# Will this change to a Trainium2 kernel pass its check?

The kernel runs 3 model parts in a row (f5, fnetb, gmlpl) on the 8 cores of one Trainium2 chip. It is written with Tile and Bass and kept as a source tree under src/, which a build step joins into one file. The check builds it, runs it in the instruction-level simulator with the race detector on, and compares the outputs with a reference. The source before the change passes.

## The change

~~~diff
--- a/src/f5/layer.py
+++ b/src/f5/layer.py
@@ -13,7 +13,7 @@
     return setter
 LOADS = [
     ("start", "mod", modulation.load), *C.X.entries("f5_x")[:1], ("start", "rope", rope.load),
-    *C.WMOD.entries("f5_w_mod"), ("x1", "lag", lag(3)), *C.X.entries("f5_x")[1:], ("x1", "qkv", qkv.load), ("x1", "lag", lag(None)),
+    *C.WMOD.entries("f5_w_mod"), ("x1", "lag", lag(5)), *C.X.entries("f5_x")[1:], ("x1", "qkv", qkv.load), ("x1", "lag", lag(None)),
     *C.WO.entries("f5_w_o"), *C.WUP.entries("f5_w_up"), ("f5_front", "own", rows), *C.WDOWN.entries("f5_w_down"),
 ]
 def head(env, ex):
@@ -52,7 +52,7 @@
     got["early"] = ex.scatter("got_early", next(mixed)[:])
     gates = {g.name: [modulation.spread(env, both, g, m, name, i) for i, (m, name) in enumerate(((2, "gate_a"), (5, "gate_f")))]
              for g in (C.LATE, C.EARLY)}
-    warm(env, 6)
+    warm(env, 8)
     late = block.run(env, C.LATE, got["late"], w["own"]["late"], gates["late"], columns, w, (0, 1, 2, 3), 5)
     early = block.run(env, C.EARLY, got["early"], w["own"]["early"], gates["early"], columns, w, (4, 5, 6, 6), 0)
     next(late)
--- a/src/fnetb/config.py
+++ b/src/fnetb/config.py
@@ -8,7 +8,7 @@
 SHARDS = {"fnetb_w_m1up": (None, EIGHT), "fnetb_b_m1up": (EIGHT,), "fnetb_w_m1down": (EIGHT, None)}
 COS_D = Blocks("cd", 6, D, 3, "f5_att", "fn1_mix")
 SIN_D = Blocks("sd", 6, D, 3, "f5_att", "fn1_mix")
-WUP0 = Blocks("wup0", 6, HID, 1, ["f5_att"] * 3 + ["f5_out"] * 3, "fn0_ffn")
+WUP0 = Blocks("wup0", 6, HID, 1, "f5_out", "fn0_ffn")
 WDOWN0 = Blocks("wdown0", 24, D, 4, ["f5_norm"] * 3 + ["f5_early"] * 3, "fn0_ffn")
 WUP1 = Blocks("wup1", 6, MINE, 6, "fn0_mix", "gm_mix")
 WDOWN1 = Blocks("wdown1", 3, D, 3, "fn0_mix", "gm_mix")
--- a/src/gmlpl/layer.py
+++ b/src/gmlpl/layer.py
@@ -1,4 +1,5 @@
 from src.common import split
+from src.common.warm import warm
 from src.gmlpl import enter, leave, spatial, tables
 LOADS = [
     ("fn0_mix", "gm_in", tables.input_weights), ("fn1_mix", "gm_norm", tables.norm_rows),
@@ -17,6 +18,7 @@
     gateT = split.inner_turned(env, hT, wgate, 8, bgate, (1, 2, 3), "gateT")
     yield
     env.enter("gm_mix")
+    warm(env, 4)
     zT = spatial.run(env, side, got, gateT, *w["pos"], g_s, b_s)
     got = leave.send(env, ex, zT, w["gm_out"][0])
     yield
--- a/src/gmlpl/spatial.py
+++ b/src/gmlpl/spatial.py
@@ -1,4 +1,5 @@
 from src.common import norms
+from src.common.warm import warm
 from src.common.env import ACT, ALU, F32
 from src.gmlpl import config as C
 def side_columns(env, ex, hT, wside, b):
@@ -21,6 +22,7 @@
     nc, k = env.nc, env.consts
     ps = env.ps("side_back", 6, (128, 8, 2, 6))
     nc.tensor.transpose(ps[:].rearrange("p r q s -> p (r q s)"), got[:], k.ident_f[0:96, 0:96])
+    warm(env, 8, 7)
     every = env.sb("side_ev", [128, 2, 8, 6], F32)
     nc.vector.tensor_copy(every[:].rearrange("p q r s -> p r q s"), ps[:])
     mv = env.sb("side_mv", [128, 2, 2], F32)
--- a/src/schedule.py
+++ b/src/schedule.py
@@ -26,7 +26,7 @@
                 warm(env, 4)
                 every, own = fnetb.first(env, ex, every, late)
                 f5.store_late(env, y0)
-                warm(env, 12)
+                warm(env, 24)
             with round_of(env, {**f5_config.REST_BUFFERS, **fnetb_config.LAST_BUFFERS, **gmlpl_config.BUFFERS}) as ex:
                 rows = fnetb.second_mixing(env, every, own)
                 tail(env, ex, rows, late, early)
@@ -35,7 +35,7 @@
     hot, cold = fnetb.last(env, ex, 1, x1, (0, 1, 2, 3, 4)), fnetb.last(env, ex, 0, x1, (5, 6, 0, 1, 5))
     next(hot)
     next(cold)
-    warm(env, 12)
+    warm(env, 18)
     next(hot)
     next(hot)
     env.w["pos"] = gmlpl_tables.token_weights(env, *env.w["gm_pos"])
@@ -44,16 +44,17 @@
     gm = gmlpl.run(env, ex, y1)
     next(gm)
     next(cold)
+    warm(env, 10)
     f5.send_rest(ex, late, early)
     next(gm)
     next(hot, None)
     next(gm)
     f5.store_rest(env, ex)
-    warm(env, 4)
+    warm(env, 6)
     next(gm)
     next(cold)
     next(cold, None)
-    warm(env, 4)
+    warm(env, 8)
     for g in (1, 0):
         fnetb.store_set(env, ex, g)
     next(gm, None)
~~~

## Review

The diff raises several warm counts, adds warm calls in src/gmlpl/layer.py and src/gmlpl/spatial.py, moves all of WUP0 to f5_out and changes lag(3) to lag(5). Where is warm defined, who calls it with which arguments, and where are Blocks and lag defined?

~~~text
$ grep -rnE 'warm|Blocks\b|lag\(|\"lag\"|WUP0|wup0' src
src/gmlpl/config.py:4:from src.common.stream import Blocks
src/gmlpl/config.py:8:WSIDE = Blocks("wside", 8, MINE, 8, "fn0_mix", "gm_in")
src/gmlpl/config.py:9:WGATE = Blocks("wgate", 8, MINE, 8, "fn0_mix", "gm_in")
src/gmlpl/config.py:10:WOUT = Blocks("wout", 3, D, 3, "fn0_mix", "gm_out")
src/gmlpl/enter.py:2:from src.common.warm import warm
src/gmlpl/enter.py:15:    warm(env, 2)
src/schedule.py:6:from src.common.warm import warm
src/schedule.py:26:                warm(env, 4)
src/schedule.py:29:                warm(env, 12)
src/schedule.py:38:    warm(env, 12)
src/schedule.py:52:    warm(env, 4)
src/schedule.py:56:    warm(env, 4)
src/common/warm.py:2:def warm(env, n, bank=BANK, size=512):
src/common/warm.py:4:        ps, zeros = env.ps("warm", bank), env.consts.zeros
src/common/stream.py:45:class Blocks:
src/common/norms.py:2:from src.common.warm import warm
src/common/norms.py:3:def stats(env, src, groups, tag, ps_bank, keep_warm=0):
src/common/norms.py:11:    warm(env, keep_warm)
src/fnetb/mixing.py:2:from src.common.warm import warm
src/fnetb/mixing.py:21:    warm(env, 3)
src/fnetb/ffn_first.py:2:from src.common.warm import warm
src/fnetb/ffn_first.py:9:    warm(env, 2, 3)
src/fnetb/config.py:4:from src.common.stream import Blocks
src/fnetb/config.py:9:COS_D = Blocks("cd", 6, D, 3, "f5_att", "fn1_mix")
src/fnetb/config.py:10:SIN_D = Blocks("sd", 6, D, 3, "f5_att", "fn1_mix")
src/fnetb/config.py:11:WUP0 = Blocks("wup0", 6, HID, 1, ["f5_att"] * 3 + ["f5_out"] * 3, "fn0_ffn")
src/fnetb/config.py:12:WDOWN0 = Blocks("wdown0", 24, D, 4, ["f5_norm"] * 3 + ["f5_early"] * 3, "fn0_ffn")
src/fnetb/config.py:13:WUP1 = Blocks("wup1", 6, MINE, 6, "fn0_mix", "gm_mix")
src/fnetb/config.py:14:WDOWN1 = Blocks("wdown1", 3, D, 3, "fn0_mix", "gm_mix")
src/fnetb/config.py:15:WEIGHTS = [COS_D, SIN_D, WUP0, WDOWN0, WUP1, WDOWN1]
src/fnetb/layer.py:6:    *C.WUP0.entries("fnetb_w_m0up"), ("f5_norm", "aff0", lambda env: tables.affine(env, 0)),
src/fnetb/layer.py:17:    return ffn_first.run(env, ex, x1, w["wup0"], w["wdown0"], *w["b0"], w["aff0"])
src/f5/config.py:4:from src.common.stream import Blocks
src/f5/config.py:20:WMOD = Blocks("wmod", 8, 768, 2, "x0", "f5_mod")
src/f5/config.py:21:X = Blocks("x", 6, D, 1, ["start", "start", "x1", "x1", "x1", "x1"], "f5_qkv")
src/f5/config.py:22:WO = Blocks("wo", 8, D, 4, "f5_mod", "f5_out")
src/f5/config.py:23:WUP = Blocks("wup", 8, HID, 2, "f5_mod", "f5_early")
src/f5/config.py:24:WDOWN = Blocks("wdown", 16, D, 4, "f5_front", "f5_early")
src/f5/layer.py:2:from src.common.warm import warm
src/f5/layer.py:10:def lag(n):
(50 lines in all)
~~~

Blocks is in src/common/stream.py line 45, and WUP0 carries a list of starting marks in src/fnetb/config.py line 11. How does Blocks turn its first and last mark into loads and placed memory, and what does the file do with the order of the loads?

~~~text
$ cat -n src/common/stream.py | sed -n '1,75p'
1	from concourse import mybir
2	RING = 24
3	BIAS_ROWS = {
4	    "bup0": (0, 0, 3072), "bout": (0, 3072, 1024), "bup": (32, 0, 2048), "bo": (32, 2048, 1024), "bdown": (32, 3072, 1024),
5	    "bdown0": (64, 0, 768), "b1up": (64, 768, 384), "b1down": (64, 1152, 768), "bside": (64, 1920, 384), "bgate": (64, 2304, 384),
6	}
7	BIAS_BYTES = 8192
8	class Stream:
9	    def __init__(self, env):
10	        self.env = env
11	        self.sems = [env.tc.alloc_semaphore(f"stream{i}") for i in range(RING)]
12	        self.n, self.gate, self.sent, self.lag = 0, None, [], None
13	    def load(self, tile, pieces, engine=None):
14	        if engine is self.env.nc.gpsimd:
15	            for dst, src in pieces:
16	                engine.dma_start(dst, src)
17	            return
18	        sem, gate, self.gate = self.sems[self.n % RING], self.gate, None
19	        total = 16 * len(pieces) + sum(n for s, n, _ in self.sent if s is sem)
20	        behind = self.sent[-self.lag] if self.lag and engine is None else None
21	        self.sent.append((sem, 16 * len(pieces), total))
22	        self.n += 1
23	        with self.env.tc.tile_critical(name=f"load{self.n}", done={(sem, 16 * len(pieces)): [tile[:]]}) as section:
24	            if gate is not None:
25	                info = mybir.DependencyInfo(mybir.DependencyClass.Sync, mybir.DependencyReason.DATA)
26	                self.env.tc.add_manual_dep(section, gate.ins.name, info, reason="the exchange has the DMA engines first")
27	            if behind is not None:
28	                self.env.nc.sync.wait_ge(behind[0], behind[2])
29	            for dst, src in pieces:
30	                (engine or self.env.nc.sync).dma_start(dst, src).then_inc(sem, 16)
31	    def hold(self, ins):
32	        self.gate = ins
33	    def row(self, name, src):
34	        line, at, width = BIAS_ROWS[name]
35	        view = self.env.bias_rows[line:line + 1, at:at + width]
36	        self.env.nc.sync.dma_start(view, src.rearrange("(a n) -> a n", a=1))
37	        return Row(view, self.env.consts.ones[line:line + 1, :])
38	class Row:
39	    def __init__(self, view, ones):
40	        self.view, self._ones = view, ones
41	    def __call__(self, col, width):
42	        return self.view[:, col:col + width]
43	    def ones(self, n):
44	        return self._ones[:, 0:n]
45	class Blocks:
46	    def __init__(self, name, n_k, width, step, first, last):
47	        self.name, self.n_k, self.width, self.step, self.last = name, n_k, width, step, last
48	        n = n_k // step
49	        self.first = [first] * n if isinstance(first, str) else first
50	        self.tiles = [None] * n
51	    def plan(self):
52	        return [(f"{self.name}.{i}", 2 * self.step * self.width, first, self.last) for i, first in enumerate(self.first)]
53	    def entries(self, key, engine=None):
54	        stages = list(dict.fromkeys(self.first))
55	        return [(stage, self.name, lambda env, stage=stage: self.load(env, env.ins[key], stage, engine)) for stage in stages]
56	    def load(self, env, src, stage=None, engine=None):
57	        for i, first in enumerate(self.first):
58	            if stage in (None, first):
59	                lo, tile = 128 * self.step * i, env.sb(f"{self.name}.{i}", [128, self.step, self.width])
60	                rows = src[lo:lo + 128 * self.step, :].rearrange("(k p) n -> p k n", p=128)
61	                env.stream.load(tile, [(tile[:], rows)], engine and getattr(env.nc, engine))
62	                self.tiles[i] = tile
63	        return self
64	    def __call__(self, k, col, width):
65	        return self.tiles[k // self.step][:, k % self.step, col:col + width]
66	def packed_row(env, name, key, groups, width):
67	    t = env.sb(name, [128, width])
68	    env.stream.load(t, [(t[:], env.ins[key].rearrange("(g a n) -> g a n", g=groups, a=1).to_broadcast([groups, 128 // groups, width]))])
69	    return t
~~~

Stream.load takes semaphore n % 24 in issue order and waits with lag on self.sent[-lag]; Blocks.plan gives each tile a first and a last stage. Who consumes plan and the LOADS lists, and who calls hold or load elsewhere?

~~~text
$ grep -rnE '\.plan\(|\.lag|\.hold\(|stream\.load|\.row\(|LOADS|def enter|\.enter\(|class Arena|def sb|def ps|STAGES|packed_row|add_manual_dep' src
src/gmlpl/config.py:23:] + norms.plan("ln_in", 4, "fn1_ffn", "gm_in")
src/gmlpl/config.py:25:    PLAN += _w.plan()
src/gmlpl/layer.py:3:LOADS = [
src/gmlpl/layer.py:13:    env.enter("gm_in")
src/gmlpl/layer.py:19:    env.enter("gm_mix")
src/gmlpl/tables.py:3:from src.common.stream import packed_row
src/gmlpl/tables.py:9:        out += [w.load(env, ins["gmlpl_w_in0"][:, cols]), env.stream.row(row, ins["gmlpl_b_in0"][cols])]
src/gmlpl/tables.py:12:    return C.WOUT.load(env, env.ins["gmlpl_w_out0"]), env.stream.row("bout", env.ins["gmlpl_b_out0"])
src/gmlpl/tables.py:15:    env.stream.load(w, [(w[:], env.ins["gmlpl_w_pos0"].rearrange("(p q) s -> p q s", q=2))])
src/gmlpl/tables.py:17:    env.stream.load(b, [(b[:], env.ins["gmlpl_b_pos0"].rearrange("(p q) a -> a q p", q=2))])
src/gmlpl/tables.py:31:    g_in = packed_row(env, "g_in", "gmlpl_g_a0", 4, 256)
src/gmlpl/tables.py:32:    b_in = packed_row(env, "b_in", "gmlpl_b_a0", 4, 256)
src/gmlpl/tables.py:33:    return g_in, b_in, packed_row(env, "g_s", "gmlpl_g_s0", 1, C.MINE), packed_row(env, "b_s", "gmlpl_b_s0", 1, C.MINE)
src/schedule.py:10:STAGES = ["start", "x0", "x1", "f5_mod", "f5_front", "f5_qkv", "f5_att", "f5_out", "f5_norm", "f5_ffn", "f5_early",
src/schedule.py:16:        env = Env(tc, ins, outs, Arena(sbuf, psum, plan, STAGES, LIMIT))
src/schedule.py:18:        env.loads = f5.LOADS + [("f5_out", "late consts", lambda env: env.consts.late(env))] + fnetb.LOADS + gmlpl.LOADS
src/schedule.py:23:                    env.enter(stage)
src/schedule.py:34:    env.enter("fn1_ffn")
src/common/arena.py:29:class Arena:
src/common/stream.py:12:        self.n, self.gate, self.sent, self.lag = 0, None, [], None
src/common/stream.py:20:        behind = self.sent[-self.lag] if self.lag and engine is None else None
src/common/stream.py:26:                self.env.tc.add_manual_dep(section, gate.ins.name, info, reason="the exchange has the DMA engines first")
src/common/stream.py:61:                env.stream.load(tile, [(tile[:], rows)], engine and getattr(env.nc, engine))
src/common/stream.py:66:def packed_row(env, name, key, groups, width):
src/common/stream.py:68:    env.stream.load(t, [(t[:], env.ins[key].rearrange("(g a n) -> g a n", g=groups, a=1).to_broadcast([groups, 128 // groups, width]))])
src/common/consts.py:27:        env.stream.load(full, [(full[:], nc.inline_tensor(picks(), name="picks")[:, :])], nc.scalar)
src/common/consts.py:47:        env.stream.load(full, [(full[:], env.nc.inline_tensor(m.reshape(128, 64), name="fold_picks")[:, :])])
src/common/env.py:10:    def enter(self, stage):
src/common/env.py:14:    def sb(self, name, shape, dtype=BF):
src/common/env.py:18:    def ps(self, name, bank, shape=(128, 512), dtype=F32):
src/fnetb/mixing.py:14:    env.stream.hold(landed)
src/fnetb/mixing.py:16:        env.enter(stage)
src/fnetb/config.py:24:    PLAN += norms.plan(f"ln_a{_s}", G, _m, _m)
src/fnetb/config.py:28:PLAN += norms.plan("ln_b0", G, "fn0_ffn", "fn0_ffn") + ffn.plan("fn0", 1536, "fn0_ffn", "fn0_ffn")
src/fnetb/config.py:32:             (f"y1_g{_g}", 384, _a, "end"), (f"y1_all{_g}", 3072, "fn1_mix", "end")] + norms.plan(f"ln_b1{_g}", 4, _a, _b)
src/fnetb/config.py:34:    PLAN += _w.plan()
src/fnetb/layer.py:3:    return [env.stream.row(name, env.ins[key]) for name, key in pairs]
src/fnetb/layer.py:4:LOADS = [
src/fnetb/layer.py:16:    env.enter("fn0_ffn")
src/fnetb/tables.py:3:from src.common.stream import packed_row
(62 lines in all)
~~~

Stages are listed in src/schedule.py line 10, an Arena is built there from the plan with a LIMIT, and src/fnetb/mixing.py line 14 holds the next load. How does src/common/arena.py place SBUF tiles and PSUM banks by stage, and when does it refuse or reuse them?

~~~text
$ cat -n src/common/arena.py | sed -n '1,70p'
1	import random
2	from concourse import mybir
3	ALIGN = 32
4	BANK = 2048
5	def fit(plan, stages, order):
6	    placed, out = [], {}
7	    for i in order:
8	        name, size, first, last = plan[i]
9	        a, b = stages.index(first), stages.index(last)
10	        size, at = -(-size // ALIGN) * ALIGN, 0
11	        for lo, hi, x, y in sorted(placed):
12	            if x <= b and a <= y and lo < at + size and at < hi:
13	                at = hi
14	        placed.append((at, at + size, a, b))
15	        out[name] = at
16	    return out, max(hi for _, hi, _, _ in placed)
17	def solve(plan, stages, limit):
18	    assert len({e[0] for e in plan}) == len(plan), "two entries share a name"
19	    assert all(stages.index(a) <= stages.index(b) for _, _, a, b in plan), "an entry ends before it starts"
20	    for seed in range(200):
21	        rnd = random.Random(seed)
22	        weight = [e[1] * (1 + (0.5 * rnd.random() if seed else 0)) for e in plan]
23	        out, end = fit(plan, stages, sorted(range(len(plan)), key=lambda i: -weight[i]))
24	        if end <= limit:
25	            return out
26	    raise AssertionError(f"no fit within {limit}; bytes per stage: {peaks(plan, stages)}")
27	def peaks(plan, stages):
28	    return {s: sum(size for _, size, a, b in plan if stages.index(a) <= i <= stages.index(b)) for i, s in enumerate(stages)}
29	class Arena:
30	    def __init__(self, sbuf, psum, plan, stages, limit):
31	        self.sbuf, self.psum = sbuf, psum
32	        self.offsets = solve(plan, stages, limit)
33	        self.sizes = {name: size for name, size, _, _ in plan}
34	    def tile(self, name, shape, dtype):
35	        words = 1
36	        for n in shape[1:]:
37	            words *= n
38	        size = words * mybir.dt.size(dtype)
39	        assert size <= self.sizes[name], f"{name}: {size} bytes, {self.sizes[name]} planned"
40	        return self.sbuf.tile(shape, dtype, name=name, offset=self.offsets[name])
41	    def bank(self, name, first, shape=(128, 512), dtype=mybir.dt.float32):
42	        return self.psum.tile(list(shape), dtype, name=name, offset=first * BANK)
~~~

src/schedule.py holds the STAGES list, LIMIT and three hunks of the diff. What is the stage order, which limit applies, and where do env.enter calls and the raised warm calls stand?

~~~text
$ cat -n src/schedule.py | sed -n '1,64p'
1	from src.common import consts
2	from src.common.arena import Arena
3	from src.common.env import Env
4	from src.common.exchange import round_of
5	from src.common.stream import Stream
6	from src.common.warm import warm
7	from src.f5 import config as f5_config, layer as f5
8	from src.fnetb import config as fnetb_config, layer as fnetb
9	from src.gmlpl import config as gmlpl_config, layer as gmlpl, tables as gmlpl_tables
10	STAGES = ["start", "x0", "x1", "f5_mod", "f5_front", "f5_qkv", "f5_att", "f5_out", "f5_norm", "f5_ffn", "f5_early",
11	          "fn0_mix", "fn0_ffn", "fn1_mix", "fn1_ffn", "fn1_early", "gm_in", "gm_mix", "gm_out", "end"]
12	LIMIT = 212800
13	def run(tc, ins, outs):
14	    plan = consts.PLAN + f5_config.PLAN + fnetb_config.PLAN + gmlpl_config.PLAN
15	    with tc.sbuf_pool(name="sbuf", bufs=1) as sbuf, tc.psum_pool(name="psum", bufs=1) as psum:
16	        env = Env(tc, ins, outs, Arena(sbuf, psum, plan, STAGES, LIMIT))
17	        env.stream = Stream(env)
18	        env.loads = f5.LOADS + [("f5_out", "late consts", lambda env: env.consts.late(env))] + fnetb.LOADS + gmlpl.LOADS
19	        with tc.manual_schedule():
20	            with round_of(env, {**f5_config.BUFFERS, **fnetb_config.FIRST_BUFFERS}) as ex:
21	                env.consts = consts.Consts(env)
22	                for stage in ("start", "x0", "x1"):
23	                    env.enter(stage)
24	                every, late, early = f5.run(env, ex)
25	                y0 = every
26	                warm(env, 4)
27	                every, own = fnetb.first(env, ex, every, late)
28	                f5.store_late(env, y0)
29	                warm(env, 12)
30	            with round_of(env, {**f5_config.REST_BUFFERS, **fnetb_config.LAST_BUFFERS, **gmlpl_config.BUFFERS}) as ex:
31	                rows = fnetb.second_mixing(env, every, own)
32	                tail(env, ex, rows, late, early)
33	def tail(env, ex, x1, late, early):
34	    env.enter("fn1_ffn")
35	    hot, cold = fnetb.last(env, ex, 1, x1, (0, 1, 2, 3, 4)), fnetb.last(env, ex, 0, x1, (5, 6, 0, 1, 5))
36	    next(hot)
37	    next(cold)
38	    warm(env, 12)
39	    next(hot)
40	    next(hot)
41	    env.w["pos"] = gmlpl_tables.token_weights(env, *env.w["gm_pos"])
42	    next(cold)
43	    y1 = next(hot)
44	    gm = gmlpl.run(env, ex, y1)
45	    next(gm)
46	    next(cold)
47	    f5.send_rest(ex, late, early)
48	    next(gm)
49	    next(hot, None)
50	    next(gm)
51	    f5.store_rest(env, ex)
52	    warm(env, 4)
53	    next(gm)
54	    next(cold)
55	    next(cold, None)
56	    warm(env, 4)
57	    for g in (1, 0):
58	        fnetb.store_set(env, ex, g)
59	    next(gm, None)
~~~

Arena reuses bytes for entries whose stage spans do not meet, and PSUM tiles go straight to bank offsets with no plan. src/f5/layer.py carries two hunks. What do lag, the LOADS order, block.run and the code around warm(env, 6) do there, and which banks do the blocks take?

~~~text
$ cat -n src/f5/layer.py | sed -n '1,72p'
1	from src.common.order import run as run_to_end
2	from src.common.warm import warm
3	from src.fnetb import tables as fnetb_tables
4	from src.f5 import attention, block, config as C, front, modulation, qkv, rope
5	def rows(env):
6	    own = {g.name: block.load_rows(env, g) for g in (C.LATE, C.EARLY)}
7	    for name, key in (("bo", "f5_b_o"), ("bup", "f5_b_up"), ("bdown", "f5_b_down")):
8	        env.w[name] = env.stream.row(name, env.ins[key])
9	    return own
10	def lag(n):
11	    def setter(env):
12	        env.stream.lag = n
13	    return setter
14	LOADS = [
15	    ("start", "mod", modulation.load), *C.X.entries("f5_x")[:1], ("start", "rope", rope.load),
16	    *C.WMOD.entries("f5_w_mod"), ("x1", "lag", lag(3)), *C.X.entries("f5_x")[1:], ("x1", "qkv", qkv.load), ("x1", "lag", lag(None)),
17	    *C.WO.entries("f5_w_o"), *C.WUP.entries("f5_w_up"), ("f5_front", "own", rows), *C.WDOWN.entries("f5_w_down"),
18	]
19	def head(env, ex):
20	    w = env.w
21	    env.enter("f5_mod")
22	    stage = front.run(env, w["x"])
23	    next(stage)
24	    sc = modulation.silu(env, w["mod"][0])
25	    heads = qkv.open_heads(env)
26	    next(stage)
27	    rows = modulation.compute(env, ex, sc, w["wmod"], w["mod"][1])
28	    env.enter("f5_front")
29	    next(stage)
30	    next(stage)
31	    tables = rope.tables(env, *w["rope"])
32	    next(stage)
33	    warm(env, 3)
34	    env.enter("f5_qkv")
35	    cols, scale = modulation.columns(env, rows)
36	    wm, col, row_v = qkv.modulate(env, *w["qkv"], cols)
37	    for _ in range(2):
38	        next(stage)
39	        warm(env, 3)
40	    xT = run_to_end(stage)
41	    qkv.run(env, xT, wm, col, *tables, heads)
42	    both = modulation.halves(env, rows)
43	    more = [lambda lo=lo: qkv.values(env, xT, wm, row_v, heads[2], lo, lo + 2, 6 + lo // 2 % 2) for lo in (0, 2, 4)]
44	    more.pop(0)()
45	    return heads, more, both, (scale, cols[:, 24:32])
46	def run(env, ex):
47	    w = env.w
48	    heads, more, both, columns = head(env, ex)
49	    env.enter("f5_att")
50	    mixed = attention.run(env, *heads, more)
51	    got = {"late": ex.scatter("got_late", next(mixed)[:])}
52	    got["early"] = ex.scatter("got_early", next(mixed)[:])
53	    gates = {g.name: [modulation.spread(env, both, g, m, name, i) for i, (m, name) in enumerate(((2, "gate_a"), (5, "gate_f")))]
54	             for g in (C.LATE, C.EARLY)}
55	    warm(env, 6)
56	    late = block.run(env, C.LATE, got["late"], w["own"]["late"], gates["late"], columns, w, (0, 1, 2, 3), 5)
57	    early = block.run(env, C.EARLY, got["early"], w["own"]["early"], gates["early"], columns, w, (4, 5, 6, 6), 0)
58	    next(late)
59	    env.enter("f5_out")
60	    next(early)
61	    next(late)
62	    env.enter("f5_norm")
63	    env.consts.finish(env, w["late consts"])
64	    next(late)
65	    next(late)
66	    next(early)
67	    env.enter("f5_ffn")
68	    y_late = run_to_end(late)
69	    every = ex.gather_packed("y_late_all", y_late, 64, C.LATE.W, (0, 1), 0, 768)
70	    y_early = run_to_end(early)
71	    w["ct"] = fnetb_tables.token_tables(env, w["ct_rows"])
72	    return every, y_late, y_early
~~~

The block.run calls of src/f5/layer.py pass banks 0-6, and lag(5) covers the x1 loads from line 16 until lag(None). For bank 7 and the other bank users, which lines of src create PSUM tiles, and what is BANK?

~~~text
$ grep -rnE 'env\.ps\(|arena\.bank|BANK|warm\(|zeros|_warm|self\.nc\b.*matmul|def ps|return self\.arena|stage ==|for .*loads' src
src/gmlpl/tables.py:23:    ps = env.ps("wpos_ps", 7, (128, 2, 2, 128), BF)
src/gmlpl/leave.py:7:    ps = env.ps("y2_ps", 3)
src/gmlpl/enter.py:9:    ps = env.ps("in_ps", 0)
src/gmlpl/enter.py:15:    warm(env, 2)
src/gmlpl/spatial.py:9:        ps = env.ps(f"side_ps{q}", 4 + q)
src/gmlpl/spatial.py:15:    ps = env.ps("side_t", 0, (12, 128))
src/gmlpl/spatial.py:22:    ps = env.ps("side_back", 6, (128, 8, 2, 6))
src/gmlpl/spatial.py:39:        ps = env.ps(f"mixed_ps{c}", 3 + c)
src/schedule.py:26:                warm(env, 4)
src/schedule.py:29:                warm(env, 12)
src/schedule.py:38:    warm(env, 12)
src/schedule.py:52:    warm(env, 4)
src/schedule.py:56:    warm(env, 4)
src/common/warm.py:1:BANK = 7
src/common/warm.py:2:def warm(env, n, bank=BANK, size=512):
src/common/warm.py:4:        ps, zeros = env.ps("warm", bank), env.consts.zeros
src/common/warm.py:6:            env.nc.tensor.matmul(ps[:, 0:size], zeros[:, 0:128], zeros[:, 0:size], start=True, stop=True)
src/common/arena.py:4:BANK = 2048
src/common/arena.py:42:        return self.psum.tile(list(shape), dtype, name=name, offset=first * BANK)
src/common/split.py:9:        ps = env.ps(f"{tag}_ps{part}", banks[part], (128, half, 2, 128), BF)
src/common/split.py:20:        ps = env.ps(f"{tag}_ps{c}", banks[c])
src/common/split.py:32:            ps = env.ps(f"{tag}_ps{q}{n}", banks[2 * q + n])
src/common/consts.py:8:    ("ones_f", 64, "start", "end"), ("zeros", 1024, "start", "end"), ("minus_half", 32, "start", "end"),
src/common/consts.py:13:    m = np.zeros((128, WIDTH), np.float32)
src/common/consts.py:37:        self.zeros = env.sb("zeros", [128, 512])
src/common/consts.py:38:        nc.gpsimd.memset(self.zeros[:], 0.0)
src/common/consts.py:42:        m = np.zeros((128, 2, 32), np.float32)
src/common/env.py:11:        for first, name, load in self.loads:
src/common/env.py:15:        return self.arena.tile(name, shape, dtype)
src/common/env.py:17:        return self.arena.tile(name, shape, F32)
src/common/env.py:18:    def ps(self, name, bank, shape=(128, 512), dtype=F32):
src/common/env.py:19:        return self.arena.bank(name, bank, shape, dtype)
src/common/ffn.py:8:        ps = env.ps(f"{tag}_ps{i}", banks[i], (128, hi - lo, 128), BF)
src/common/ffn.py:23:        ps = env.ps(f"{tag}_up{i}", banks[i])
src/common/norms.py:3:def stats(env, src, groups, tag, ps_bank, keep_warm=0):
src/common/norms.py:9:    ps = env.ps(f"{tag}_ps", ps_bank, (128, groups, 6))
src/common/norms.py:11:    warm(env, keep_warm)
src/fnetb/mixing.py:8:        ps = env.ps(f"u_ps{sub}", part, (128, 3, 128))
src/fnetb/mixing.py:17:    ps = env.ps(f"y_ps{sub}", 2)
src/fnetb/mixing.py:21:    warm(env, 3)
(74 lines in all)
~~~

The grep shows BANK = 7 in src/common/warm.py, and wpos_ps in src/gmlpl/tables.py line 23 also takes bank 7; the list ended at 40 of 74 lines, so other users stay open. How is wpos_ps filled and drained?

~~~text
$ cat -n src/gmlpl/tables.py | sed -n '1,36p'
1	from concourse import bass
2	from src.common.env import ALU, BF
3	from src.common.stream import packed_row
4	from src.gmlpl import config as C
5	def input_weights(env):
6	    ins, out = env.ins, []
7	    for w, row, first in ((C.WSIDE, "bside", C.WIDE), (C.WGATE, "bgate", 0)):
8	        cols = bass.ds(env.pid * C.MINE + first, C.MINE)
9	        out += [w.load(env, ins["gmlpl_w_in0"][:, cols]), env.stream.row(row, ins["gmlpl_b_in0"][cols])]
10	    return out
11	def output_weights(env):
12	    return C.WOUT.load(env, env.ins["gmlpl_w_out0"]), env.stream.row("bout", env.ins["gmlpl_b_out0"])
13	def load_token_weights(env):
14	    w = env.sb("wpos", [128, 2, C.T])
15	    env.stream.load(w, [(w[:], env.ins["gmlpl_w_pos0"].rearrange("(p q) s -> p q s", q=2))])
16	    b = env.sb("bpos", [1, 2, 128])
17	    env.stream.load(b, [(b[:], env.ins["gmlpl_b_pos0"].rearrange("(p q) a -> a q p", q=2))])
18	    return w, b
19	def token_weights(env, w, b):
20	    nc = env.nc
21	    for q in range(2):
22	        nc.gpsimd.affine_select(w[:, q, :], w[:, q, :], [[-1, C.T]], ALU.is_ge, 0.0, base=q, channel_multiplier=2)
23	    ps = env.ps("wpos_ps", 7, (128, 2, 2, 128), BF)
24	    for src in range(2):
25	        for q in range(2):
26	            nc.tensor.transpose(ps[:, src, q, :], w[:, q, src:C.T:2], env.consts.ident[:])
27	    wT = env.sb("wposT", [128, 2, C.T])
28	    nc.scalar.copy(wT[:], ps[:].rearrange("p s q t -> p s (q t)"))
29	    return wT, b
30	def norm_rows(env):
31	    g_in = packed_row(env, "g_in", "gmlpl_g_a0", 4, 256)
32	    b_in = packed_row(env, "b_in", "gmlpl_b_a0", 4, 256)
33	    return g_in, b_in, packed_row(env, "g_s", "gmlpl_g_s0", 1, C.MINE), packed_row(env, "b_s", "gmlpl_b_s0", 1, C.MINE)
~~~

Lines 23-28 of src/gmlpl/tables.py fill wpos_ps and drain it by nc.scalar.copy before any added warm in program order. WUP0 now starts at f5_out, so Arena may lay other entries there. Which plan entries end or start at f5_att, f5_out or f5_qkv?

~~~text
$ grep -rnE 'f5_att|f5_out|f5_qkv|f5_norm\"|\.load\(|def load' src
src/gmlpl/tables.py:9:        out += [w.load(env, ins["gmlpl_w_in0"][:, cols]), env.stream.row(row, ins["gmlpl_b_in0"][cols])]
src/gmlpl/tables.py:12:    return C.WOUT.load(env, env.ins["gmlpl_w_out0"]), env.stream.row("bout", env.ins["gmlpl_b_out0"])
src/gmlpl/tables.py:13:def load_token_weights(env):
src/gmlpl/tables.py:15:    env.stream.load(w, [(w[:], env.ins["gmlpl_w_pos0"].rearrange("(p q) s -> p q s", q=2))])
src/gmlpl/tables.py:17:    env.stream.load(b, [(b[:], env.ins["gmlpl_b_pos0"].rearrange("(p q) a -> a q p", q=2))])
src/schedule.py:10:STAGES = ["start", "x0", "x1", "f5_mod", "f5_front", "f5_qkv", "f5_att", "f5_out", "f5_norm", "f5_ffn", "f5_early",
src/schedule.py:18:        env.loads = f5.LOADS + [("f5_out", "late consts", lambda env: env.consts.late(env))] + fnetb.LOADS + gmlpl.LOADS
src/common/stream.py:13:    def load(self, tile, pieces, engine=None):
src/common/stream.py:55:        return [(stage, self.name, lambda env, stage=stage: self.load(env, env.ins[key], stage, engine)) for stage in stages]
src/common/stream.py:56:    def load(self, env, src, stage=None, engine=None):
src/common/stream.py:61:                env.stream.load(tile, [(tile[:], rows)], engine and getattr(env.nc, engine))
src/common/stream.py:68:    env.stream.load(t, [(t[:], env.ins[key].rearrange("(g a n) -> g a n", g=groups, a=1).to_broadcast([groups, 128 // groups, width]))])
src/common/consts.py:9:    ("fold_f", 256, "f5_out", "f5_norm"), ("fold", 128, "f5_out", "end"), ("bias_rows", BIAS_BYTES, "start", "end"),
src/common/consts.py:27:        env.stream.load(full, [(full[:], nc.inline_tensor(picks(), name="picks")[:, :])], nc.scalar)
src/common/consts.py:47:        env.stream.load(full, [(full[:], env.nc.inline_tensor(m.reshape(128, 64), name="fold_picks")[:, :])])
src/fnetb/config.py:9:COS_D = Blocks("cd", 6, D, 3, "f5_att", "fn1_mix")
src/fnetb/config.py:10:SIN_D = Blocks("sd", 6, D, 3, "f5_att", "fn1_mix")
src/fnetb/config.py:11:WUP0 = Blocks("wup0", 6, HID, 1, ["f5_att"] * 3 + ["f5_out"] * 3, "fn0_ffn")
src/fnetb/config.py:12:WDOWN0 = Blocks("wdown0", 24, D, 4, ["f5_norm"] * 3 + ["f5_early"] * 3, "fn0_ffn")
src/fnetb/config.py:19:    ("ct_rows", 1024, "f5_out", "f5_ffn"), ("st_rows", 1024, "f5_out", "f5_ffn"), ("ct", 1024, "f5_out", "fn1_mix"),
src/fnetb/config.py:26:PLAN += [(f"{_k}_{_v}0", 768, "f5_norm", "fn0_ffn") for _k in "gb" for _v in "ab"]
src/fnetb/layer.py:5:    *C.COS_D.entries("fnetb_cos_d"), *C.SIN_D.entries("fnetb_sin_d"), ("f5_out", "ct_rows", tables.load_token_rows),
src/fnetb/layer.py:6:    *C.WUP0.entries("fnetb_w_m0up"), ("f5_norm", "aff0", lambda env: tables.affine(env, 0)),
src/fnetb/layer.py:7:    ("f5_norm", "b0", lambda env: biases(env, ("bup0", "fnetb_b_m0up"), ("bdown0", "fnetb_b_m0down"))),
src/fnetb/tables.py:5:def load_token_rows(env):
src/fnetb/tables.py:9:        env.stream.load(rows, own_rows(rows, env.ins[key], 0, 2, env.pid))
src/build.py:158:def load(name):
src/f5/config.py:21:X = Blocks("x", 6, D, 1, ["start", "start", "x1", "x1", "x1", "x1"], "f5_qkv")
src/f5/config.py:22:WO = Blocks("wo", 8, D, 4, "f5_mod", "f5_out")
src/f5/config.py:32:    ("mod_mine", 1536, "start", "f5_mod"), ("mod_rows", 1536, "start", "f5_qkv"), ("mod_cols", 192, "f5_qkv", "f5_ffn"),
src/f5/config.py:33:    ("mod_scale", 32, "f5_qkv", "f5_ffn"), ("mod_hl", 768, "f5_qkv", "f5_att"), ("mod_pick", 32, "f5_qkv", "f5_att"),
src/f5/config.py:34:    ("mod1", 32, "f5_qkv", "f5_qkv"), ("mod0", 32, "f5_qkv", "f5_qkv"),
src/f5/config.py:35:    ("xhat0", 2048, "f5_mod", "f5_qkv"), ("xhat1", 2048, "f5_mod", "f5_qkv"), ("x_st0", 64, "f5_mod", "f5_qkv"),
src/f5/config.py:36:    ("x_st1", 64, "f5_mod", "f5_qkv"), ("x_mv0", 32, "f5_mod", "f5_qkv"), ("x_mv1", 32, "f5_mod", "f5_qkv"),
src/f5/config.py:37:    ("xT", 12288, "f5_mod", "f5_att"),
src/f5/config.py:38:    ("wqkv", 6144, "start", "f5_qkv"), ("wqkv_m", 6144, "f5_front", "f5_att"), ("bqkv", 768, "start", "f5_qkv"),
src/f5/config.py:39:    ("c_row", 1024, "f5_qkv", "f5_qkv"), ("c_col", 32, "f5_qkv", "f5_qkv"), ("c_v", 256, "f5_qkv", "f5_att"),
src/f5/config.py:40:    ("cs", 768, "start", "f5_front"), ("csT", 1536, "f5_front", "f5_front"), ("rope", 768, "f5_front", "f5_qkv"),
src/f5/config.py:41:    ("rope_f", 1536, "start", "f5_front"), ("cosT", 1536, "f5_front", "f5_qkv"), ("sinT", 1536, "f5_front", "f5_qkv"),
src/f5/config.py:42:    ("q_b", 1536, "f5_qkv", "f5_qkv"), ("k_b", 1536, "f5_qkv", "f5_qkv"),
(66 lines in all)
~~~

WUP0.0-2 move from behind cd and sd at f5_att to behind late consts and the token rows at f5_out, so ring slots move; f5/config.py lines 37-39 end xT and wqkv_m at f5_att. What do the docs say of reused ring semaphores and of done=?

~~~text
$ grep -rnE '[Ss]emaphore.{0,60}(race|reuse|happens|order)|race.{0,60}semaphore|tile_critical.{0,80}(done|sem)|done=' docs
(library or docs, not printed)
~~~

The grep pointed to docs/trainium-docs/programming-models/02-tile.md lines 135-160, where sections with done= may share one semaphore and values count from the section's entry. Does a second section on a ring semaphore wait for the first one's count, or may its increments satisfy the earlier wait?

~~~text
$ cat -n docs/trainium-docs/programming-models/02-tile.md | sed -n '116,172p'
(library or docs, not printed)
~~~

Line 157 of that page says that, with done=, an increment of a listed semaphore waits for the full count of the section before; for increments by the section's own core, ring reuse then likely mixes no counts. Which remaining lines name bank 7 or pass statistics banks, and what are the attention entries ending at f5_att?

~~~text
$ grep -rnE '\b7\b|stats\(|6 \+|"f5_att", "f5_(att|out)"|"f5_qkv", "f5_att"|inner_turned\(|side_columns\(|ffn\.(up|run|turn)|xT\[|wm\[|"(q|k)T|banks = |norms\.[a-z]+\(' src
src/gmlpl/config.py:23:] + norms.plan("ln_in", 4, "fn1_ffn", "gm_in")
src/gmlpl/layer.py:15:    side, got = spatial.side_columns(env, ex, hT, wside, bside)
src/gmlpl/layer.py:17:    gateT = split.inner_turned(env, hT, wgate, 8, bgate, (1, 2, 3), "gateT")
src/gmlpl/tables.py:23:    ps = env.ps("wpos_ps", 7, (128, 2, 2, 128), BF)
src/gmlpl/enter.py:16:    mv = norms.stats(env, ps[:, 0:256], 4, "ln_in", 1, 4)
src/gmlpl/enter.py:19:    norms.apply(env, h[:], ps[:, 0:256], mv, C.EPS, g_in[:], b_in[:], tmp[:])
src/gmlpl/spatial.py:4:def side_columns(env, ex, hT, wside, b):
src/gmlpl/spatial.py:14:        nc.vector.bn_stats(st[:, q, :], side[:, q, :])
src/gmlpl/spatial.py:30:    norms.rstd(env, root[:], mv[:, :, 1], C.EPS)
src/schedule.py:10:STAGES = ["start", "x0", "x1", "f5_mod", "f5_front", "f5_qkv", "f5_att", "f5_out", "f5_norm", "f5_ffn", "f5_early",
src/common/warm.py:1:BANK = 7
src/common/split.py:16:def inner_turned(env, xT, w, n_k, bias, banks, tag):
src/common/split.py:23:            nc.tensor.matmul(ps[:, 0:T], w(k, 128 * c, 128), xT[:, k].rearrange("p q t -> p (q t)"), start=False, stop=k == n_k - 1)
src/common/ffn.py:15:    return lambda k: xT[:, k % blocks, n * (k // blocks):n * (k // blocks) + n]
src/common/norms.py:3:def stats(env, src, groups, tag, ps_bank, keep_warm=0):
src/common/norms.py:6:    nc.vector.bn_stats(own[:, 0, :], src)
src/fnetb/mixing.py:22:    mv = norms.stats(env, ps[:, 0:C.W], C.G, f"ln_a{sub}", 3, 5)
src/fnetb/mixing.py:24:    norms.apply(env, out[:], ps[:, 0:C.W], mv, C.EPS, affine["ga"][:], affine["ba"][:], tmp[:])
src/fnetb/ffn_first.py:6:    x1T = ffn.turned(env, "x1T_0", x1, C.W, (3, 4))
src/fnetb/ffn_first.py:7:    hid = ffn.hidden(env, "fn0", ffn.pick(x1T, C.G, 3), 6, C.G, 1536, wup, bup, (5, 6, 7))
src/fnetb/ffn_first.py:8:    hidT = ffn.turned(env, "fn0_hidT", hid, 1536, (0, 1))
src/fnetb/ffn_first.py:13:    mv = norms.stats(env, ps[:, 0:C.W], C.G, "ln_b0", 3)
src/fnetb/ffn_first.py:16:    norms.apply(env, x[:], ps[:, 0:C.W], mv, C.EPS, affine["gb"][:], affine["bb"][:], tmp[:])
src/fnetb/config.py:24:    PLAN += norms.plan(f"ln_a{_s}", G, _m, _m)
src/fnetb/config.py:28:PLAN += norms.plan("ln_b0", G, "fn0_ffn", "fn0_ffn") + ffn.plan("fn0", 1536, "fn0_ffn", "fn0_ffn")
src/fnetb/config.py:32:             (f"y1_g{_g}", 384, _a, "end"), (f"y1_all{_g}", 3072, "fn1_mix", "end")] + norms.plan(f"ln_b1{_g}", 4, _a, _b)
src/fnetb/tables.py:15:    ps = env.ps("ct_ps", 7, (128, 4, 2, 64), BF)
src/fnetb/ffn_last.py:9:    hidT = split.inner_turned(env, xT, wup, 6, bup, banks[2:5], f"hidT{g}")
src/fnetb/ffn_last.py:16:    mv = norms.stats(env, ps[:, 0:W], 4, f"ln_b1{g}", banks[1], 3 * g)
src/fnetb/ffn_last.py:19:    norms.apply(env, out[:], ps[:, 0:W], mv, C.EPS, affine["gb"][:], affine["bb"][:], tmp[:])
src/f5/config.py:33:    ("mod_scale", 32, "f5_qkv", "f5_ffn"), ("mod_hl", 768, "f5_qkv", "f5_att"), ("mod_pick", 32, "f5_qkv", "f5_att"),
src/f5/config.py:39:    ("c_row", 1024, "f5_qkv", "f5_qkv"), ("c_col", 32, "f5_qkv", "f5_qkv"), ("c_v", 256, "f5_qkv", "f5_att"),
src/f5/config.py:47:    ("v_a", 1568, "f5_front", "f5_att"), ("neg_m", 32, "f5_att", "f5_att"),
src/f5/config.py:48:    ("p0", 9216, "f5_att", "f5_att"), ("p1", 9216, "f5_att", "f5_att"), ("rec", 64, "f5_att", "f5_att"),
src/f5/config.py:54:             (f"mix_{_n}", 256 * _g.slots, "f5_att", "f5_out"), (f"got_{_n}", 256 * _g.slots, "start", "f5_out"),
src/f5/config.py:58:    PLAN += norms.plan(f"ln_{_n}", _g.G, "f5_out", _b) + ffn.plan(_n, 2 * _w, "f5_out", _b)
src/f5/layer.py:43:    more = [lambda lo=lo: qkv.values(env, xT, wm, row_v, heads[2], lo, lo + 2, 6 + lo // 2 % 2) for lo in (0, 2, 4)]
src/f5/front.py:8:        nc.vector.bn_stats(st[:, u, :], x(i, 512 * u, 512))
src/f5/front.py:11:    norms.rstd(env, mv[:, 1:2], mv[:, 1:2], C.EPS)
src/f5/front.py:20:    nc.scalar.copy(xT[:, :, 128 * i:128 * i + 128], ps[:])
(53 lines in all)
~~~

The grep showed p0, p1, v_a and neg_m ending at f5_att and mix and got lasting to f5_out; bank 7 appears in ct_ps, wpos_ps, ffn_first and qkv.values. The list stopped at 40 of 53 lines, so the attention readers stay unshown. Does the changed kernel pass the check?

## Verdict

1. WUP0.0-2 start at f5_out instead of f5_att. By arena.py:5-16 this removes conflicts, but the greedy placement may move other entries. They may now use bytes of xT, wqkv_m, c_v, mod_hl, p0 and p1, which end at f5_att. f5/layer.py:50-54 steps attention twice and spreads mod_hl before f5_out is entered at line 59; mix and got last to f5_out. The attention body was not read, and the fit under 212800 was not computed: both stay open, likely harmless.
2. The load order moves late consts and the token rows ahead of WUP0.0-2, so ring slots shift. Each section lists its own semaphore in done= (stream.py:23), and by 02-tile.md:157 an increment of a listed semaphore waits for the full count of the section before. Ring reuse therefore likely mixes no counts.
3. lag(5) waits on an older load (stream.py:20, 28), which was issued earlier on another of 24 semaphores. This loosens a pacing wait; tile readers keep the waits that done= gives. No deadlock or data race follows.
4. The new warm calls write bank 7. wpos_ps is drained by the scalar copy at tables.py:28 before them in program order. side_back is bank 6, gateT uses 1-3, side_ps 4 and 5, and the tail sets use 0-6. The raised counts keep their places.
5. The weightiest risk is the new SBUF placement; weighed as open, it likely holds. Outcome: passes.

Forecast: passes.

## The check

~~~text
tile_stack_f5_fnetb_gmlpl.py: 34 modules, 1282 lines
Relative error of output 0 in the simulator: 2.514e-03
Relative error of output 1 in the simulator: 4.560e-03
Relative error of output 2 in the simulator: 5.998e-03
1 passed
~~~

## What the pass rests on

The kernel passed with the added warm(env, 8, 7), issued between the transpose into side_back (bank 6) and its drain. Which statements in src/gmlpl/spatial.py read side_back after that warm, and which banks are in use around it?

~~~text
$ cat -n src/gmlpl/spatial.py | sed -n '1,50p'
1	from src.common import norms
2	from src.common.warm import warm
3	from src.common.env import ACT, ALU, F32
4	from src.gmlpl import config as C
5	def side_columns(env, ex, hT, wside, b):
6	    nc, k = env.nc, env.consts
7	    side = env.sb("side", [128, 2, C.MINE])
8	    st = env.sb("side_st", [128, 2, 6], F32)
9	    for q in range(2):
10	        ps = env.ps(f"side_ps{q}", 4 + q)
11	        for i in range(9):
12	            left, right = (b.ones(128), b(0, C.MINE)) if i == 0 else (hT[:, i - 1, q, :], wside(i - 1, 0, C.MINE))
13	            nc.tensor.matmul(ps[:, 0:C.MINE], left, right, start=i == 0, stop=i == 8)
14	        nc.scalar.activation(side[:, q, :], ps[:, 0:C.MINE], ACT.Gelu_apprx_tanh)
15	        nc.vector.bn_stats(st[:, q, :], side[:, q, :])
16	    ps = env.ps("side_t", 0, (12, 128))
17	    nc.tensor.transpose(ps[:], st[:].rearrange("p q s -> p (q s)"), k.ident_f[:])
18	    row = env.sb("side_row", [12, 128], F32)
19	    nc.vector.tensor_copy(row[:], ps[:])
20	    return side, ex.gather("side_got", row[:], "R s t -> S (R s) t")
21	def run(env, side, got, gateT, wposT, bpos, g_s, b_s):
22	    nc, k = env.nc, env.consts
23	    ps = env.ps("side_back", 6, (128, 8, 2, 6))
24	    nc.tensor.transpose(ps[:].rearrange("p r q s -> p (r q s)"), got[:], k.ident_f[0:96, 0:96])
25	    warm(env, 8, 7)
26	    every = env.sb("side_ev", [128, 2, 8, 6], F32)
27	    nc.vector.tensor_copy(every[:].rearrange("p q r s -> p r q s"), ps[:])
28	    mv = env.sb("side_mv", [128, 2, 2], F32)
29	    for q in range(2):
30	        nc.vector.bn_aggr(mv[:, q, :], every[:, q, :, :].rearrange("p r s -> p (r s)"))
31	    root = env.sb("side_rs", [128, 2], F32)
32	    norms.rstd(env, root[:], mv[:, :, 1], C.EPS)
33	    norm = env.sb("side_n", [128, 2, C.MINE])
34	    tmp = env.sb("side_tmp", [128, 2, C.MINE])
35	    for q in range(2):
36	        nc.vector.scalar_tensor_tensor(tmp[:, q, :], side[:, q, :], mv[:, q, 0:1], g_s[:], ALU.subtract, ALU.mult)
37	    for q in range(2):
38	        nc.vector.scalar_tensor_tensor(norm[:, q, :], tmp[:, q, :], root[:, q:q + 1], b_s[:], ALU.mult, ALU.add)
39	    zT = env.sb("zT", [128, 3, C.T])
40	    for c in range(3):
41	        ps = env.ps(f"mixed_ps{c}", 3 + c)
42	        nc.tensor.matmul(ps[:, 0:C.T], k.ones[0:1, 0:128], bpos[:].rearrange("a q p -> a (q p)"), start=True, stop=False)
43	        for q in range(2):
44	            nc.tensor.matmul(ps[:, 0:C.T], norm[:, q, 128 * c:128 * c + 128], wposT[:, q, :], start=False, stop=q == 1)
45	        nc.vector.tensor_tensor(zT[:, c, :], ps[:, 0:C.T], gateT[:, c, :], ALU.mult)
46	    return zT
~~~

arena.py line 42 passes offset= to psum.tile. What does Tile do when a new tile takes the bytes of an older one that is read later: a wait for a release, a refusal, or an overwrite?

~~~text
$ grep -rnE 'offset=|potentially conflicting|waiting for tile slot|implicit.{0,20}release|releas.{0,60}(overlap|same bytes|earlier tile)' docs/trainium-docs/programming-models/02-tile.md
(library or docs, not printed)
~~~

Lines 23-27 show side_back in bank 6 filled before and read after the added warm. The Tile page, line 48, says the first write to overlapping offset tiles waits for the last use of the earlier tile. With warm in bank 6, does the traced order still allow that last use?

The bank choice of the added warm in src/gmlpl/spatial.py line 25 guards side_back: the transpose at line 24 fills bank 6, the tensor_copy at line 27 reads it, and bank 7 keeps the warm matmuls off those bytes. In bank 6 the first write of the warm tile must wait for the last use of side_back, which stands later in the traced order under manual_schedule. The scheduler of Tile should likely find no order and stop at the build with a deadlock.

~~~diff
--- a/src/gmlpl/spatial.py
+++ b/src/gmlpl/spatial.py
@@ -22,7 +22,7 @@
     nc, k = env.nc, env.consts
     ps = env.ps("side_back", 6, (128, 8, 2, 6))
     nc.tensor.transpose(ps[:].rearrange("p r q s -> p (r q s)"), got[:], k.ident_f[0:96, 0:96])
-    warm(env, 8, 7)
+    warm(env, 8, 6)
     every = env.sb("side_ev", [128, 2, 8, 6], F32)
     nc.vector.tensor_copy(every[:].rearrange("p q r s -> p r q s"), ps[:])
     mv = env.sb("side_mv", [128, 2, 2], F32)
~~~

A deadlock at the build is likely: Tile's scheduler should report instructions waiting for a tile slot or release, with the warm tile waiting for side_back in bank 6; the 8 cores likely never run.

~~~text
tile_stack_f5_fnetb_gmlpl.py: 34 modules, 1282 lines
Relative error of output 0 in the simulator: 2.514e-03
Relative error of output 1 in the simulator: 4.560e-03
Relative error of output 2 in the simulator: 5.998e-03
1 passed
~~~

Warm in bank 6 passed, likely because the reader of side_back is a vector copy that does not stand behind PE. A tile that PE itself uses after warm could be a case that fails. Does src/fnetb/ffn_last.py leave such a tile open across the yields around the warms in the tail?

~~~text
$ cat -n src/fnetb/ffn_last.py | sed -n '1,40p'
1	from src.common import norms, packed, split
2	from src.fnetb import config as C
3	W = C.D // 4
4	def run(env, ex, g, x1, wup, wdown, bup, bdown, affine, banks):
5	    nc = env.nc
6	    every = ex.gather_packed(f"m_all{g}", x1, 64, C.W, (g,))
7	    yield
8	    xT = split.turn(env, every, 6, banks[0:2], f"mT{g}")
9	    hidT = split.inner_turned(env, xT, wup, 6, bup, banks[2:5], f"hidT{g}")
10	    yield
11	    got = split.partial_sums(env, ex, f"part_got{g}", hidT, wdown, C.D, banks[0:4], f"part{g}")
12	    yield
13	    ps = env.ps(f"fn1_down{g}", banks[4])
14	    own = lambda c: packed.picks(env.consts.ident, x1, 64, C.W, range(32 * g, 32 * g + 32), W * c, W)
15	    split.fold(env, ps, got, C.D, bdown, own)
16	    mv = norms.stats(env, ps[:, 0:W], 4, f"ln_b1{g}", banks[1], 3 * g)
17	    out = env.sb(f"y1_g{g}", [128, W])
18	    tmp = env.fp(f"fn_tmp1{g}", [128, W])
19	    norms.apply(env, out[:], ps[:, 0:W], mv, C.EPS, affine["gb"][:], affine["bb"][:], tmp[:])
20	    yield out
21	    ex.gather_packed(f"y1_all{g}", out, 32, W, (0,))
22	def store(env, ex, g):
23	    env.nc.sync.dma_start(env.outs[1][256 * g:256 * g + 256, :].rearrange("(p q) c -> p q c", q=2), ex[f"y1_all{g}"][:])
~~~

A second candidate is the WUP0 stage, which fixes both plan and load. Which lines of src/f5/config.py give the HID and the entries live from f5_att?

~~~text
$ grep -rnE 'HID|^PLAN|, "(f5_[a-z]+|start|end)"\)' src/f5/config.py
5:T, D, HID, HEADS, DH = 768, 1024, 2048, 2, 64
20:WMOD = Blocks("wmod", 8, 768, 2, "x0", "f5_mod")
21:X = Blocks("x", 6, D, 1, ["start", "start", "x1", "x1", "x1", "x1"], "f5_qkv")
22:WO = Blocks("wo", 8, D, 4, "f5_mod", "f5_out")
23:WUP = Blocks("wup", 8, HID, 2, "f5_mod", "f5_early")
24:WDOWN = Blocks("wdown", 16, D, 4, "f5_front", "f5_early")
29:PLAN = [
30:    ("condr", 256, "start", "f5_mod"), ("cond_t", 512, "start", "f5_mod"),
31:    ("cond_s", 512, "start", "f5_mod"), ("cond_c", 32, "start", "f5_mod"), ("bmod", 1536, "start", "f5_mod"),
32:    ("mod_mine", 1536, "start", "f5_mod"), ("mod_rows", 1536, "start", "f5_qkv"), ("mod_cols", 192, "f5_qkv", "f5_ffn"),
33:    ("mod_scale", 32, "f5_qkv", "f5_ffn"), ("mod_hl", 768, "f5_qkv", "f5_att"), ("mod_pick", 32, "f5_qkv", "f5_att"),
34:    ("mod1", 32, "f5_qkv", "f5_qkv"), ("mod0", 32, "f5_qkv", "f5_qkv"),
35:    ("xhat0", 2048, "f5_mod", "f5_qkv"), ("xhat1", 2048, "f5_mod", "f5_qkv"), ("x_st0", 64, "f5_mod", "f5_qkv"),
36:    ("x_st1", 64, "f5_mod", "f5_qkv"), ("x_mv0", 32, "f5_mod", "f5_qkv"), ("x_mv1", 32, "f5_mod", "f5_qkv"),
37:    ("xT", 12288, "f5_mod", "f5_att"),
38:    ("wqkv", 6144, "start", "f5_qkv"), ("wqkv_m", 6144, "f5_front", "f5_att"), ("bqkv", 768, "start", "f5_qkv"),
39:    ("c_row", 1024, "f5_qkv", "f5_qkv"), ("c_col", 32, "f5_qkv", "f5_qkv"), ("c_v", 256, "f5_qkv", "f5_att"),
40:    ("cs", 768, "start", "f5_front"), ("csT", 1536, "f5_front", "f5_front"), ("rope", 768, "f5_front", "f5_qkv"),
41:    ("rope_f", 1536, "start", "f5_front"), ("cosT", 1536, "f5_front", "f5_qkv"), ("sinT", 1536, "f5_front", "f5_qkv"),
42:    ("q_b", 1536, "f5_qkv", "f5_qkv"), ("k_b", 1536, "f5_qkv", "f5_qkv"),
43:    ("rope_c0", 768, "f5_qkv", "f5_qkv"), ("rope_c1", 768, "f5_qkv", "f5_qkv"),
44:    ("rope_s0", 768, "f5_qkv", "f5_qkv"), ("rope_s1", 768, "f5_qkv", "f5_qkv"),
45:    ("q_a0", 1536, "f5_front", "f5_att"), ("q_a1", 1536, "f5_front", "f5_att"),
46:    ("k_a0", 1536, "f5_front", "f5_att"), ("k_a1", 1536, "f5_front", "f5_att"),
47:    ("v_a", 1568, "f5_front", "f5_att"), ("neg_m", 32, "f5_att", "f5_att"),
48:    ("p0", 9216, "f5_att", "f5_att"), ("p1", 9216, "f5_att", "f5_att"), ("rec", 64, "f5_att", "f5_att"),
51:for _g, _b in ((LATE, "f5_ffn"), (EARLY, "f5_early")):
54:             (f"mix_{_n}", 256 * _g.slots, "f5_att", "f5_out"), (f"got_{_n}", 256 * _g.slots, "start", "f5_out"),
55:             (f"mixT_{_n}", 16 * _g.rows, "f5_out", "f5_out"), (f"tmp_{_n}", 4 * _w, "f5_out", _b),
~~~

The lines of src/fnetb/ffn_last.py do not show a PSUM tile of a PE accumulation left open at a yield, so they point to no bank to try. The change also moves lag, whose wait at src/common/stream.py line 28 uses the recorded total. What happens when that count exceeds the issued increments?

The lag(5) wait is safe because src/common/stream.py lines 19-21 record a total that loads already issued on that semaphore reach, and line 28 makes the sync engine wait for exactly it. With 16 more, the count needs the next load on the same ring slot, 24 loads later by line 18. On a sync queue in traced order that load likely stands behind the waiting one, so the wait can never be met. The kernel should deadlock, likely in the run on a stream semaphore, or already in the scheduler.

~~~diff
--- a/src/common/stream.py
+++ b/src/common/stream.py
@@ -25,7 +25,7 @@
                 info = mybir.DependencyInfo(mybir.DependencyClass.Sync, mybir.DependencyReason.DATA)
                 self.env.tc.add_manual_dep(section, gate.ins.name, info, reason="the exchange has the DMA engines first")
             if behind is not None:
-                self.env.nc.sync.wait_ge(behind[0], behind[2])
+                self.env.nc.sync.wait_ge(behind[0], behind[2] + 16)
             for dst, src in pieces:
                 (engine or self.env.nc.sync).dma_start(dst, src).then_inc(sem, 16)
     def hold(self, ins):
~~~

A deadlock is likely: the sync engine should wait at the first x1 load with lag for a stream semaphore count that only a later load in its own queue could add, and no output should be compared.

~~~text
tile_stack_f5_fnetb_gmlpl.py: 34 modules, 1282 lines
E   concourse.bass_interp.DeadlockException: Deadlock detected!
Core 0 deadlocked waiting for Sem105 (stream4), sem=16 is_ge 32 in I-182
Core 0 deadlocked waiting for Sem110 (stream9), sem=0 is_ge 16 in I-356
Core 0 deadlocked waiting for Sem138 (DVE_88), sem=15 is_ge 20 in I-3133
Core 0 deadlocked waiting for Sem152 (PE_88), sem=27 is_ge 35 in I-373
Core 0 deadlocked waiting for Sem138 (DVE_88), sem=15 is_ge 19 in I-361
(cores stuck: [0, 1, 2, 3, 4, 5, 6, 7]; every core's waits and its program are in check.log)
1 failed
~~~

## Why

The lag wait at src/common/stream.py line 28 uses the total recorded when an earlier load was issued. With 16 added, the run deadlocked on all 8 cores; core 0 showed stream4 at 16, waiting for 32. That bears out the recorded total, but no run isolates the WUP0 move, its SBUF placement or 5 against 3.

The first try slipped in holding that bank 7 guards side_back and that a reader later in the traced order deadlocks a warm in bank 6. That reader is a copy on nc.vector, while warm issues nc.tensor matmuls, and the bank 6 version passed.

In these runs, waiting for the recorded total of an earlier load held, while waiting for 16 more than that total deadlocked.

Read before the verdict: src/common/stream.py:1-75, src/common/arena.py:1-70, src/schedule.py:1-64, src/f5/layer.py:1-72, src/gmlpl/tables.py:1-36, docs/trainium-docs/programming-models/02-tile.md:116-172.
